# Will this change to a Trainium2 kernel pass its check?

The kernel runs 3 model parts in a row (unet, mamba780, pythia1b) on the 8 cores of one Trainium2 chip. It is written with Tile and Bass and kept as a source tree under src/, which a build step joins into one file. The check builds it, runs it in the instruction-level simulator with the race detector on, and compares the outputs with a reference. The source before the change passes.

## The change

~~~diff
--- a/src/common/exchange.py
+++ b/src/common/exchange.py
@@ -14,15 +14,11 @@
     def straight(piece, a, b):
         to_all(k, buf[:, 0:8, a:b], wide[:, a:b], "R p t -> S p R t", arrival(k, n, piece), local)
     k.pool.wait_ge(sem, value - 1)
-    if n == 2:
-        probe(k, "g2")
     straight("A", 0, cut)
     k.pool.wait_ge(sem, value)
     for h in range(2):
         to_all(k, buf[:, 8 + h, 0:width], fold[h : 32 * js : 2, :], "R (j c) t -> S (R c) (j t)", arrival(k, n, "F"), local, j=js)
     straight("B", cut, width)
-    if n == 2:
-        probe_wait(k, "g2")
 def engines(rank):
     mask = get_cc_xor_peer_info(rank, rank).peer_dma_mask
     return [e for e in range(16) if mask >> e & 1]
@@ -51,25 +47,6 @@
         r = arm.logical % CORES
         if r:
             k.pool.wait_ge(k.sem("p2p"), calls * len(engines(r)))
-            k.pool.wait_ge(k.sem("in.x"), 35)
-        else:
-            k.pool.nop()
-DBG = {"g2": [("in.x", 32), ("in.g", 16), ("in.v1", 32), ("in.v", 256), ("in.grp", 1), ("in.pe", 3), ("in.dv", 9)],
-       "p24": [("un.qa", 2), ("un.qd", 3), ("un.cv", 4), ("un.res", 2), ("un.sc", 6), ("un.mx", 12), ("un.st", 10)],
-       "po": [("mc.ac", 5), ("mc.pe", 5), ("mc.dv", 6), ("md.ac", 7), ("md.dv", 9), ("md.pe", 1), ("mf.pe", 5)]}
-def probe(k, name):
-    for arm in k.pool.switch_core_id(n=128):
-        r = arm.logical % CORES
-        if r == 0:
-            k.pool.nop()
-            continue
-        peer = get_cc_xor_peer_info(arm.logical, r)
-        k.pool.remote_sem_update(k.sem(DBG[name][r - 1][0]), k.sem("in.x"), peer.peer_pid, peer.peer_routing_id, 1 << engines(r)[0])
-def probe_wait(k, name):
-    for arm in k.pool.switch_core_id(n=128):
-        if arm.logical % CORES == 0:
-            for r in range(1, CORES):
-                k.pool.wait_ge(k.sem(DBG[name][r - 1][0]), DBG[name][r - 1][1] + 1)
         else:
             k.pool.nop()
 
--- a/src/mamba/output.py
+++ b/src/mamba/output.py
@@ -1,4 +1,4 @@
-from src.common.exchange import probe, probe_wait, to_all
+from src.common.exchange import to_all
 from src.common.kernel import ALU, AXIS, BF
 from src.common.roots import by_act
 from src.common.stream import RING, TURN, ring
@@ -39,10 +39,8 @@
     p.wait_ge(k.sem("mg.sq"), 1)
     to_all(k, s["ssg24"][:].unsqueeze(2), s["ssq"][128 - LAST : 128, 2:3], "R p i -> S p R i", here, sent)
     p.wait_ge(k.sem("mo.p24"), 1)
-    probe(k, "p24")
     for n in range(3):
         to_all(k, s["r24"][:, :, 512 * n : 512 * n + 512], s["p24"][32 * n : 32 * n + LAST, :], "R (h a) c -> S (R a) h c", here, sent, h=2)
-    probe_wait(k, "p24")
 def sum24(k, bank):
     s, pe, v, dv = k.sb, k.pe, k.dve, k.sem("mo.dv24")
     bank_s = bank[:, 12 * LAST : 13 * LAST]
--- a/src/mamba/rows.py
+++ b/src/mamba/rows.py
@@ -54,12 +54,10 @@
     for x in range(3 * j, 3 * j + 3):
         k.pool.wait_ge(*copied(k, x))
     src = k.sb["pb"][:, j] if j < 2 else k.sb["pb2"][:]
-    for n in range(3):
-        part = slice(512 * n, 512 * n + 512)
-        deal(k, k.sb["rb"][:, BLOCKS[j], part], src[:, part], "R (S a) c -> S (R a) c", k.sem(f"mr.r{j}"), k.sem("mr.l"))
+    deal(k, k.sb["rb"][:, BLOCKS[j]], src, "R (S a) c -> S (R a) c", k.sem(f"mr.r{j}"), k.sem("mr.l"))
 def finish(k, j, bank, *waits):
     s, pe, v, i = k.sb, k.pe, k.dve, BLOCKS[j]
-    for wait in ((k.sem(f"mr.r{j}"), 48), *waits):
+    for wait in ((k.sem(f"mr.r{j}"), 16), *waits):
         pe.wait_ge(*wait)
     for n in range(3):
         mm = pe.matmul(bank[32 * n : 32 * n + 32, :], s["pick"][:, 0:32], s["rb"][:, i, 512 * n : 512 * n + 512], tile_position=(0, 32 * n))
--- a/src/pythia/output.py
+++ b/src/pythia/output.py
@@ -1,4 +1,4 @@
-from src.common.exchange import deal, probe, probe_wait, to_all
+from src.common.exchange import deal, to_all
 from src.common.kernel import ALU, AXIS
 from src.common.stream import RING, TURN, ring
 from src.common.turn import columns, turn
@@ -31,9 +31,7 @@
     v.wait_ge(k.sem("po.pe"), 1)
     v.tensor_copy(s["po"][:].rearrange("p c t -> p (c t)"), bank[:, 0 : TOK * CHUNKS]).then_inc(dv, 1)
     p.wait_ge(dv, 3)
-    probe(k, "po")
     deal(k, s["rv"][:], s["po"][:].rearrange("p c t -> p (c t)"), "R p (S f) -> S p R f", k.sem("po.r"), k.sem("mg.l"))
-    probe_wait(k, "po")
 def reduce_dve(k):
     s, v, dv = k.sb, k.dve, k.sem("po.dv")
     v.wait_ge(k.sem("po.r"), 16)
--- a/src/pythia/plan.py
+++ b/src/pythia/plan.py
@@ -20,10 +20,6 @@
 L_VP, L_UP0, L_UP1, L_DN0, L_PO, L_DN1 = range(MAMBA_LOADS, MAMBA_LOADS + 6)
 def _thirds(dst, src, cuts):
     return [(dst[:, a:b], src[:, a:b]) for a, b in zip(cuts, cuts[1:])]
-def _columns(dst, src):
-    n = dst.shape[-1]
-    cuts = (0, n * 3 // 8, n * 11 // 16, n)
-    return [(dst[:, :, a:b], src[:, :, a:b]) for a, b in zip(cuts, cuts[1:])]
 def _rows(x):
     return x.rearrange("(k p) n -> p k n", p=128)
 def early(k):
@@ -34,11 +30,12 @@
 def values(k):
     return [_thirds(k.sb["vp"], k.ins["pythia1b_v_past"].rearrange("b o s e -> s (b o) e"), (0, 8, 16, 24))]
 def up(k, half):
-    chunks = slice(8 * half, 8 * half + 8)
-    return [_columns(k.sb["wup"][:, chunks], _rows(k.ins["pythia1b_w_up"])[:, chunks])]
+    cuts = (0, 3, 6, 8) if half == 0 else (8, 11, 14, 16)
+    return [_thirds(k.sb["wup"], _rows(k.ins["pythia1b_w_up"]), cuts)]
 def down(k, half):
-    chunks = slice(4 * half, 4 * half + 4)
-    return [_columns(k.sb["wdown"][:, chunks], _rows(k.ins["pythia1b_w_down"])[:, chunks])]
+    cuts = (0, 2, 3, 4) if half == 0 else (4, 6, 7, 8)
+    return [_thirds(k.sb["wdown"], _rows(k.ins["pythia1b_w_down"]), cuts)]
 def out(k):
-    return [_columns(k.sb["pwo"], _rows(k.ins["pythia1b_w_o"]))]
+    o, w = _rows(k.ins["pythia1b_w_o"]), k.sb["pwo"]
+    return [[(w[:, 0], o[:, 0]), (w[:, 1, 0:1024], o[:, 1, 0:1024]), (w[:, 1, 1024:2048], o[:, 1, 1024:2048])]]
 
--- a/src/schedule.py
+++ b/src/schedule.py
@@ -8,8 +8,12 @@
 from src.pythia import attention as p_attention, ffn, norm as p_norm, output as p_output, plan as pythia, prep as p_prep, qkv as p_qkv
 from src.unet import attention, conv, load, output, plan as unet
 from src.unet.config import TAPS
-def after_gather(k, n, eng=None):
-    (eng or k.sp).wait_ge(k.sem(f"agl{n}"), PIECES)
+def after_sends(k, n, *engs):
+    for eng in engs:
+        eng.wait_ge(k.sem(f"agl{n}"), PIECES)
+def after_gather(k, n, *engs):
+    for eng in engs:
+        eng.wait_ge(arrival(k, n, "B"), 16 * (n // 2 + 1))
 def unet_layer(k):
     load.dmas(k)
     stream.issue(k, unet.L_C1, unet.taps(k, 1, TAPS[:2]))
@@ -24,20 +28,20 @@
     prep.dmas(k)
     warm(k, 22, k.ps[7])
     conv.convolve1(k)
-    after_gather(k, 0)
+    after_sends(k, 0, k.sp, k.pool)
+    stream.issue_by(k.pool, k.sem("w.qkv"), pythia.attention(k, "k"))
     stream.issue(k, unet.L_C2, unet.taps(k, 2, TAPS) + q[:1])
     conv.block2(k)
-    after_gather(k, 1)
+    after_sends(k, 1, k.sp, k.act)
     stream.issue(k, unet.L_K, key[:1] + q[1:] + key[1:])
-    after_gather(k, 1, k.act)
     stream.issue_by(k.act, k.sem("w.v"), unet.value(k))
     stream.issue_by(k.act, k.sem("w.o"), unet.out(k))
     warm(k, 20, k.ps[0])
     conv.convolve2(k)
-    after_gather(k, 1, k.pool)
+    after_sends(k, 1, k.pool)
     stream.issue_by(k.pool, k.sem("w.qkv"), pythia.attention(k, "q"))
     conv.block3(k)
-    after_gather(k, 2)
+    after_gather(k, 2, k.sp)
     stream.issue(k, mamba.L_U, mamba.loads(k))
     stream.issue(k, pythia.L_KP, pythia.early(k))
     stream.issue(k, mamba.L_O, mamba.output_loads(k))
@@ -55,7 +59,7 @@
     p_prep.columns(k, k.ps[5])
     p_prep.keys(k, (k.ps[0], k.ps[1]), k.ps[7])
 def mamba_stream(k, y0):
-    after_gather(k, 4)
+    after_sends(k, 4, k.sp)
     stream.issue(k, pythia.L_VP, pythia.values(k) + pythia.up(k, 0) + pythia.up(k, 1))
     output.own_rows(k, y0)
     k.sp.wait_ge(k.sem("mj.pe"), 8)
@@ -88,7 +92,7 @@
     k.pool.wait_ge(k.sem("mj.pe"), 6)
     rows.residual(k)
     output.send_rows(k, y0)
-    stream.issue_by(k.pool, k.sem("w.qkv"), pythia.attention(k, "kv"))
+    stream.issue_by(k.pool, k.sem("w.qkv"), pythia.attention(k, "v"))
     rows.repeat(k)
     for x in (2, 3, 4):
         m_conv.taps(k, x)
@@ -200,7 +204,7 @@
     for n in range(5):
         k.pool.wait_ge(k.sem(f"agl{n}"), PIECES)
     k.pool.wait_ge(k.sem("mg.l"), 16 * 6)
-    k.pool.wait_ge(k.sem("mr.l"), 16 * 9)
+    k.pool.wait_ge(k.sem("mr.l"), 16 * 3)
     sends_done(k, 4)
 def store(k, out, dram):
     with k.tc.If(k.rank(k.sp) == 0):
~~~

## Review

The diff takes the probe calls and the probe block out of src/common/exchange.py, and replaces after_gather by a wait on arrival(k, n, "B") with the value 16 * (n // 2 + 1). What do arrival, the gather, to_all and deal do with semaphores, and who could meet that value?

~~~text
$ cat -n src/common/exchange.py | sed -n '1,80p'
1	from concourse.replica_groups import get_cc_xor_peer_info
2	from src.common.kernel import CORES
3	PIECES = 64
4	def to_all(k, dst, src, pattern, arrived, local, **sizes):
5	    return k.pool.remote_dma_broadcast_einops(dst, src, remote_sem=arrived, local_sem=local, repeat=pattern, sizes=sizes or None)
6	def deal(k, dst, src, pattern, arrived, local):
7	    return k.pool.remote_dma_broadcast_einops(dst, src, remote_sem=arrived, local_sem=local, rearrange=pattern)
8	def arrival(k, n, piece):
9	    return k.sem(f"ag{n % 2}{piece}")
10	def gather160(k, n, buf, wide, fold, cut, sem, value):
11	    width = wide.shape[1]
12	    js = width // 128
13	    local = k.sem(f"agl{n}")
14	    def straight(piece, a, b):
15	        to_all(k, buf[:, 0:8, a:b], wide[:, a:b], "R p t -> S p R t", arrival(k, n, piece), local)
16	    k.pool.wait_ge(sem, value - 1)
17	    if n == 2:
18	        probe(k, "g2")
19	    straight("A", 0, cut)
20	    k.pool.wait_ge(sem, value)
21	    for h in range(2):
22	        to_all(k, buf[:, 8 + h, 0:width], fold[h : 32 * js : 2, :], "R (j c) t -> S (R c) (j t)", arrival(k, n, "F"), local, j=js)
23	    straight("B", cut, width)
24	    if n == 2:
25	        probe_wait(k, "g2")
26	def engines(rank):
27	    mask = get_cc_xor_peer_info(rank, rank).peer_dma_mask
28	    return [e for e in range(16) if mask >> e & 1]
29	GAIN = sum(len(engines(r)) for r in range(1, CORES))
30	def to_rank0(k, moves, sem):
31	    for arm in k.pool.switch_core_id(n=128):
32	        r = arm.logical % CORES
33	        if r == 0:
34	            k.pool.nop()
35	            continue
36	        peer = get_cc_xor_peer_info(arm.logical, r)
37	        assert peer.peer_dma_mask == sum(1 << e for e in engines(r))
38	        todo = moves(r)
39	        for i, (dst, src) in enumerate(todo):
40	            mask = sum(1 << e for e in engines(r)[i :: len(todo)])
41	            k.pool.remote_dma(dst, src, k.sem(sem), k.sem("p2p"), peer.peer_pid, peer.peer_routing_id, mask)
42	def on_rank0_wait(k, sem, value, ready):
43	    for arm in k.pool.switch_core_id(n=128):
44	        if arm.logical % CORES == 0:
45	            k.pool.wait_ge(k.sem(sem), value)
46	        else:
47	            k.pool.nop()
48	    k.pool.nop().then_inc(k.sem(ready), 1)
49	def sends_done(k, calls):
50	    for arm in k.pool.switch_core_id(n=128):
51	        r = arm.logical % CORES
52	        if r:
53	            k.pool.wait_ge(k.sem("p2p"), calls * len(engines(r)))
54	            k.pool.wait_ge(k.sem("in.x"), 35)
55	        else:
56	            k.pool.nop()
57	DBG = {"g2": [("in.x", 32), ("in.g", 16), ("in.v1", 32), ("in.v", 256), ("in.grp", 1), ("in.pe", 3), ("in.dv", 9)],
58	       "p24": [("un.qa", 2), ("un.qd", 3), ("un.cv", 4), ("un.res", 2), ("un.sc", 6), ("un.mx", 12), ("un.st", 10)],
59	       "po": [("mc.ac", 5), ("mc.pe", 5), ("mc.dv", 6), ("md.ac", 7), ("md.dv", 9), ("md.pe", 1), ("mf.pe", 5)]}
60	def probe(k, name):
61	    for arm in k.pool.switch_core_id(n=128):
62	        r = arm.logical % CORES
63	        if r == 0:
64	            k.pool.nop()
65	            continue
66	        peer = get_cc_xor_peer_info(arm.logical, r)
67	        k.pool.remote_sem_update(k.sem(DBG[name][r - 1][0]), k.sem("in.x"), peer.peer_pid, peer.peer_routing_id, 1 << engines(r)[0])
68	def probe_wait(k, name):
69	    for arm in k.pool.switch_core_id(n=128):
70	        if arm.logical % CORES == 0:
71	            for r in range(1, CORES):
72	                k.pool.wait_ge(k.sem(DBG[name][r - 1][0]), DBG[name][r - 1][1] + 1)
73	        else:
74	            k.pool.nop()
~~~

Arrival semaphores are shared by gathers of equal parity (src/common/exchange.py line 9), and the probes made rank 0 wait for one increment from each other rank; those lines show no reader of arrivals. Which lines of src wait on arrival, agl, gather160, the mr semaphores, and the tiles rb, pb and pb2 named in the diff?

~~~text
$ grep -rnE 'arrival\(|gather160|agl|mr\.|"rb"|"pb2?"|after_gather|PIECES|own_rows|send_rows' src
src/mamba/norm.py:11:            eng.wait_ge(arrival(k, GATHER, piece), value)
src/mamba/rows.py:10:    deal(k, s["rx"][:, :, 0:1280], s["xt"][:, 0:3], "R (S a) i c -> S a i (R c)", k.sem("mr.x"), k.sem("mg.l"))
src/mamba/rows.py:12:    k.pool.wait_ge(k.sem("mr.x"), 16)
src/mamba/rows.py:13:    k.pool.tensor_copy(k.sb["rx"][:, :, 1280:CH], k.sb["rx"][:, :, 0:256]).then_inc(k.sem("mr.dup"), 1)
src/mamba/rows.py:16:    for wait in ((k.sem("mr.dup"), 1), *waits):
src/mamba/rows.py:20:    mm.then_inc(k.sem("mr.sp"), 1)
src/mamba/rows.py:21:    k.act.wait_ge(k.sem("mr.sp"), j + 1)
src/mamba/rows.py:22:    k.act.copy(s["rxs"][:, i], bank[0:96, :]).then_inc(k.sem("mr.rx"), 1)
src/mamba/rows.py:28:        deal(k, k.sb["ssr"][32 * n : 32 * n + ROWS], k.sb["ssq"][:], "R (S a) i -> S a R i", k.sem("mr.s"), k.sem("mg.l"))
src/mamba/rows.py:30:    v, dv, rs = k.dve, k.sem("mr.dv"), k.sb["rs"][:]
src/mamba/rows.py:31:    v.wait_ge(k.sem("mr.s"), 48)
src/mamba/rows.py:36:    by_pool(k, rs).then_inc(k.sem("mr.pool"), 1)
src/mamba/rows.py:38:    return k.sem(f"mr.e{WHO[x]}"), WHO[: x + 1].count(WHO[x])
src/mamba/rows.py:45:    mm.then_inc(k.sem("mr.pe"), 1)
src/mamba/rows.py:49:    dst = (k.sb["pb"][:, j] if j < 2 else k.sb["pb2"][:])[:, 512 * n : 512 * n + 512]
src/mamba/rows.py:50:    eng.wait_ge(k.sem("mr.pe"), x + 1)
src/mamba/rows.py:56:    src = k.sb["pb"][:, j] if j < 2 else k.sb["pb2"][:]
src/mamba/rows.py:59:        deal(k, k.sb["rb"][:, BLOCKS[j], part], src[:, part], "R (S a) c -> S (R a) c", k.sem(f"mr.r{j}"), k.sem("mr.l"))
src/mamba/rows.py:62:    for wait in ((k.sem(f"mr.r{j}"), 48), *waits):
src/mamba/rows.py:65:        mm = pe.matmul(bank[32 * n : 32 * n + 32, :], s["pick"][:, 0:32], s["rb"][:, i, 512 * n : 512 * n + 512], tile_position=(0, 32 * n))
src/mamba/rows.py:66:    mm.then_inc(k.sem("mr.fin"), 1)
src/mamba/rows.py:67:    for wait in ((k.sem("mr.fin"), j + 1), (k.sem("mr.pool"), 1), (k.sem("mr.rx"), 3)):
src/mamba/rows.py:69:    v.scalar_tensor_tensor(s["yb"][0:96, i], bank[0:96, :], s["rs"][:, i : i + 1], s["rxs"][:, i], ALU.mult, ALU.add).then_inc(k.sem("mr.y"), 1)
src/mamba/rows.py:74:    k.pool.wait_ge(k.sem("mr.y"), j + 1)
src/mamba/rows.py:75:    k.act.wait_ge(k.sem("mr.y"), j + 1)
src/mamba/plan.py:11:PLAN += pack("UG", 0, [("rx", (ROWS, 3, CH), BF), ("r24", (96, 2, CH), BF), ("link", (P, 384), BF), ("put2", (P, 2, 128), BF), ("pb", (P, 2, CH), BF),
src/mamba/plan.py:15:PLAN += pack("MA", 7680, [("rb", (P, 3, CH), BF)])
src/mamba/plan.py:30:PLAN += pack("UG", 12288, [("pb2", (P, CH), BF)])
src/schedule.py:3:from src.common.exchange import GAIN, PIECES, arrival, on_rank0_wait, sends_done
src/schedule.py:11:def after_gather(k, n, eng=None):
src/schedule.py:12:    (eng or k.sp).wait_ge(k.sem(f"agl{n}"), PIECES)
src/schedule.py:23:    k.act.wait_ge(arrival(k, 0, "B"), 16)
src/schedule.py:27:    after_gather(k, 0)
src/schedule.py:30:    after_gather(k, 1)
src/schedule.py:32:    after_gather(k, 1, k.act)
src/schedule.py:37:    after_gather(k, 1, k.pool)
src/schedule.py:40:    after_gather(k, 2)
src/schedule.py:44:    after_gather(k, 2, k.pool)
src/schedule.py:58:    after_gather(k, 4)
src/schedule.py:60:    output.own_rows(k, y0)
(65 lines in all)
~~~

In src/schedule.py, what stands ahead on each engine at the hunks around lines 8 to 62?

~~~text
$ cat -n src/schedule.py | sed -n '9,88p'
9	from src.unet import attention, conv, load, output, plan as unet
10	from src.unet.config import TAPS
11	def after_gather(k, n, eng=None):
12	    (eng or k.sp).wait_ge(k.sem(f"agl{n}"), PIECES)
13	def unet_layer(k):
14	    load.dmas(k)
15	    stream.issue(k, unet.L_C1, unet.taps(k, 1, TAPS[:2]))
16	    q, key = unet.query_key(k, "q"), unet.query_key(k, "k")
17	    load.turn(k)
18	    prep.columns_begin(k)
19	    rows.squares_begin(k)
20	    prep.masks(k)
21	    conv.block1(k)
22	    load.late_dmas(k)
23	    k.act.wait_ge(arrival(k, 0, "B"), 16)
24	    prep.dmas(k)
25	    warm(k, 22, k.ps[7])
26	    conv.convolve1(k)
27	    after_gather(k, 0)
28	    stream.issue(k, unet.L_C2, unet.taps(k, 2, TAPS) + q[:1])
29	    conv.block2(k)
30	    after_gather(k, 1)
31	    stream.issue(k, unet.L_K, key[:1] + q[1:] + key[1:])
32	    after_gather(k, 1, k.act)
33	    stream.issue_by(k.act, k.sem("w.v"), unet.value(k))
34	    stream.issue_by(k.act, k.sem("w.o"), unet.out(k))
35	    warm(k, 20, k.ps[0])
36	    conv.convolve2(k)
37	    after_gather(k, 1, k.pool)
38	    stream.issue_by(k.pool, k.sem("w.qkv"), pythia.attention(k, "q"))
39	    conv.block3(k)
40	    after_gather(k, 2)
41	    stream.issue(k, mamba.L_U, mamba.loads(k))
42	    stream.issue(k, pythia.L_KP, pythia.early(k))
43	    stream.issue(k, mamba.L_O, mamba.output_loads(k))
44	    after_gather(k, 2, k.pool)
45	    stream.issue_by(k.pool, k.sem("w.dt"), mamba.dt_loads(k))
46	    prep.columns(k, k.ps[7])
47	    prep.diagonals(k)
48	    warm(k, 18, k.ps[5])
49	    attention.run(k, p_prep.dmas)
50	    conv.send(k, 3, "gB")
51	    prep.gains(k)
52	    k.pe.wait_ge(k.sem("un.h"), 8)
53	    warm(k, 14, k.ps[5])
54	    output.project(k)
55	    p_prep.columns(k, k.ps[5])
56	    p_prep.keys(k, (k.ps[0], k.ps[1]), k.ps[7])
57	def mamba_stream(k, y0):
58	    after_gather(k, 4)
59	    stream.issue(k, pythia.L_VP, pythia.values(k) + pythia.up(k, 0) + pythia.up(k, 1))
60	    output.own_rows(k, y0)
61	    k.sp.wait_ge(k.sem("mj.pe"), 8)
62	    stream.issue(k, pythia.L_DN0, pythia.down(k, 0))
63	def mamba_layer(k, y0):
64	    b = k.ps
65	    k.pe.wait_ge(k.sem("pk.ac"), 6)
66	    output.turn_rows(k)
67	    norm.squares(k)
68	    proj.first(k, (b[3], b[1], b[2]))
69	    proj.dt(k, b[0])
70	    norm.sums(k, b[7])
71	    proj.channels(k, b[4], 128)
72	    decay.steps(k, b[0])
73	    proj.channels(k, b[5], 256)
74	    decay.cumulate(k, b[0])
75	    decay.fades(k, 0, b[7])
76	    norm.spread(k, b[6])
77	    m_conv.pad(k)
78	    decay.fades(k, 1, b[0])
79	    for x in (2, 0, 1, 3, 4):
80	        m_conv.scale(k, x)
81	    decay.fades(k, 2, b[7])
82	    m_conv.taps(k, 0)
83	    decay.fades(k, 3, b[0])
84	    m_conv.taps(k, 1)
85	    decay.fades(k, 4, b[7])
86	    proj.gate(k, b[6], 2, "mn.dv", 2)
87	    gate.copy_z(k, 2, b[6])
88	    k.pool.wait_ge(k.sem("mj.pe"), 6)
~~~

The listing shows pb and pb2 in UG, rb in MA, and two lines, 40 and 44 of src/schedule.py, calling after_gather(k, 2). The diff also issues attention(k, "k") before conv.block2. What do src/pythia/plan.py's packs, attention and the weight loads say of address, pieces and size?

~~~text
$ cat -n src/pythia/plan.py | sed -n '1,48p'
1	from src.common.arena import pack
2	from src.common.kernel import BF, F32, P
3	from src.mamba.plan import L_KP, LOADS as MAMBA_LOADS
4	from src.pythia.config import CHUNKS, HEAD, NROWS, OWN, TOK, UP
5	PLAN = pack("PK", 0, [("kT", (P, 2, TOK, 128), BF), ("pwq", (P, CHUNKS, HEAD), BF), ("pwk", (P, CHUNKS, HEAD), BF), ("pwv", (P, CHUNKS, HEAD), BF),
6	                      ("vp", (P, TOK, HEAD), BF)])
7	PLAN += pack("MA", 0, [("kp", (P, TOK, HEAD), BF)])
8	PLAN += pack("UW", 0, [("wup", (P, CHUNKS, 128 * UP), BF)])
9	PLAN += [("wdown", (P, UP, 2048), BF, "MW", 0), ("pwo", (P, 2, 2048), BF, "MW", 32768)]
10	PLAN += pack("SPARE", 3584, [("prow", (NROWS, 128), BF), ("pcol", (P, NROWS), F32), ("rot", (64, 64), BF)])
11	PLAN += pack("UA", 1280, [("y2row", (TOK, 2048), BF)])
12	PLAN += pack("UA", 6400, [
13	    ("xT", (P, CHUNKS, TOK), BF), ("ha", (P, CHUNKS, TOK), BF), ("hm", (P, CHUNKS, TOK), BF), ("pgain", (P, 4, CHUNKS, TOK), BF), ("pt1", (P, CHUNKS, TOK), BF),
14	    ("xf", (P, OWN, TOK), F32), ("xsq", (P, OWN, TOK), BF), ("xh", (P, OWN, TOK), BF), ("rsb", (P, TOK), F32), ("lnm", (P, TOK), F32), ("lnr", (P, TOK), F32),
15	    ("dgs", (TOK, TOK), F32), ("qk", (P, 2, 2, TOK), BF), ("vT", (P, 2, TOK), F32), ("prod", (P, 2, TOK), F32), ("sS", (P, TOK), F32),
16	    ("pe1", (TOK, 130), BF), ("pT", (P, TOK), BF), ("dg2", (TOK, 2, TOK), F32), ("rp", (P, 2, TOK), F32), ("mixT", (P, 2, TOK), BF),
17	    ("upb", (P, UP, TOK), F32), ("hid", (P, UP, TOK), BF), ("eye8", (P, 128), BF)])
18	PLAN += pack("MA", 0, [("rv", (P, 8, 2 * TOK), F32), ("po", (P, CHUNKS, TOK), F32), ("ysl", (P, 2, TOK), F32),
19	                          ("y2s", (TOK, HEAD), BF), ("smx", (TOK, 4), F32)])
20	L_VP, L_UP0, L_UP1, L_DN0, L_PO, L_DN1 = range(MAMBA_LOADS, MAMBA_LOADS + 6)
21	def _thirds(dst, src, cuts):
22	    return [(dst[:, a:b], src[:, a:b]) for a, b in zip(cuts, cuts[1:])]
23	def _columns(dst, src):
24	    n = dst.shape[-1]
25	    cuts = (0, n * 3 // 8, n * 11 // 16, n)
26	    return [(dst[:, :, a:b], src[:, :, a:b]) for a, b in zip(cuts, cuts[1:])]
27	def _rows(x):
28	    return x.rearrange("(k p) n -> p k n", p=128)
29	def early(k):
30	    past = k.ins["pythia1b_k_past"].rearrange("b o s e -> s (b o) e")
31	    return [_thirds(k.sb["kp"], past, (0, 8, 16, 24))]
32	def attention(k, names):
33	    return [(k.sb[f"pw{x}"][:], _rows(k.ins[f"pythia1b_w_{x}"])) for x in names]
34	def values(k):
35	    return [_thirds(k.sb["vp"], k.ins["pythia1b_v_past"].rearrange("b o s e -> s (b o) e"), (0, 8, 16, 24))]
36	def up(k, half):
37	    chunks = slice(8 * half, 8 * half + 8)
38	    return [_columns(k.sb["wup"][:, chunks], _rows(k.ins["pythia1b_w_up"])[:, chunks])]
39	def down(k, half):
40	    chunks = slice(4 * half, 4 * half + 4)
41	    return [_columns(k.sb["wdown"][:, chunks], _rows(k.ins["pythia1b_w_down"])[:, chunks])]
42	def out(k):
43	    return [_columns(k.sb["pwo"], _rows(k.ins["pythia1b_w_o"]))]
~~~

The diff places after_sends(k, 0, k.sp, k.pool) ahead of conv.block2. For the w.qkv counts and the regions, which lines of src wait on w.qkv, name the key weight tiles, or place a pack at any offset?

~~~text
$ grep -rnE 'w\.qkv|pack\(|"wqkv"|"wk"|"pwk"|def issue|def ring|in\.x|wait_arrival|def attention' src
src/mamba/plan.py:7:PLAN = pack("CONST", 4096, [("tri", (P, 128), F32), ("ones_f", (P, 128), F32), ("mask4", (P, 512), BF), ("mask_f", (P, 512), F32)])
src/mamba/plan.py:8:PLAN += pack("MW", 0, [("wub", (P, KC, WIDTH), BF), ("wz", (P, KC, MINE), BF), ("wdt", (P, KC, HEADS), BF)])
src/mamba/plan.py:9:PLAN += pack("CONST", 1632, [("tri_bf", (P, 128), BF), ("dah", (P, 18), BF), ("dal", (P, 18), BF), ("gT24", (P, 3, 32), BF)])
src/mamba/plan.py:10:PLAN += pack("MO", 0, [("wor", (P, 3, CH), BF)])
src/mamba/plan.py:11:PLAN += pack("UG", 0, [("rx", (ROWS, 3, CH), BF), ("r24", (96, 2, CH), BF), ("link", (P, 384), BF), ("put2", (P, 2, 128), BF), ("pb", (P, 2, CH), BF),
src/mamba/plan.py:13:PLAN += pack("UG", 9216, [("yb", (P, 3, 512), BF)])
src/mamba/plan.py:14:PLAN += pack("UG", 15360, [("p24", (96, 512), BF)])
src/mamba/plan.py:15:PLAN += pack("MA", 7680, [("rb", (P, 3, CH), BF)])
src/mamba/plan.py:16:PLAN += pack("UA", 6400, [
src/mamba/plan.py:19:PLAN += pack("UA", 19456, [("wcol", (P, 10), BF), ("pick", (P, 80), BF)])
src/mamba/plan.py:20:PLAN += pack("UA", 2560, [("xrow", (LAST, CH), BF), ("xres", (P, 12, LAST), BF)])
src/mamba/plan.py:21:PLAN += pack("MA", 0, [("sq", (P, CHUNKS, 384), BF)])
src/mamba/plan.py:22:PLAN += pack("MA", 0, [("sz", (P, 3, MINE), BF), ("mg", (P, 3, MINE), BF), ("gT", (P, 3, 384), BF), ("sqj", (P, MINE), BF)])
src/mamba/plan.py:23:PLAN += pack("MA", 7680, [("Rb", (P, 384), F32), ("uS", (P, 5, 392), BF), ("valT", (P, 3, 384), BF), ("putT", (P, 384), BF), ("getT", (P, 384), BF)])
src/mamba/plan.py:24:PLAN += pack("MA", 16992, [
src/mamba/plan.py:30:PLAN += pack("UG", 12288, [("pb2", (P, CH), BF)])
src/mamba/plan.py:31:PLAN += pack("MA", 16992, [("rxs", (96, 3, 512), BF)])
src/pythia/plan.py:5:PLAN = pack("PK", 0, [("kT", (P, 2, TOK, 128), BF), ("pwq", (P, CHUNKS, HEAD), BF), ("pwk", (P, CHUNKS, HEAD), BF), ("pwv", (P, CHUNKS, HEAD), BF),
src/pythia/plan.py:7:PLAN += pack("MA", 0, [("kp", (P, TOK, HEAD), BF)])
src/pythia/plan.py:8:PLAN += pack("UW", 0, [("wup", (P, CHUNKS, 128 * UP), BF)])
src/pythia/plan.py:10:PLAN += pack("SPARE", 3584, [("prow", (NROWS, 128), BF), ("pcol", (P, NROWS), F32), ("rot", (64, 64), BF)])
src/pythia/plan.py:11:PLAN += pack("UA", 1280, [("y2row", (TOK, 2048), BF)])
src/pythia/plan.py:12:PLAN += pack("UA", 6400, [
src/pythia/plan.py:18:PLAN += pack("MA", 0, [("rv", (P, 8, 2 * TOK), F32), ("po", (P, CHUNKS, TOK), F32), ("ysl", (P, 2, TOK), F32),
src/pythia/plan.py:32:def attention(k, names):
src/pythia/qkv.py:3:WEIGHTS = ("pwq", "pwk", "pwv")
src/pythia/qkv.py:8:    pe.wait_ge(k.sem("w.qkv"), 16 * 3)
src/schedule.py:38:    stream.issue_by(k.pool, k.sem("w.qkv"), pythia.attention(k, "q"))
src/schedule.py:91:    stream.issue_by(k.pool, k.sem("w.qkv"), pythia.attention(k, "kv"))
src/common/arena.py:10:def pack(region, byte, tensors):
src/common/stream.py:3:def ring(k, i):
src/common/stream.py:7:def issue(k, first, loads):
src/common/stream.py:14:def issue_by(eng, sem, parts):
src/common/exchange.py:54:            k.pool.wait_ge(k.sem("in.x"), 35)
src/common/exchange.py:57:DBG = {"g2": [("in.x", 32), ("in.g", 16), ("in.v1", 32), ("in.v", 256), ("in.grp", 1), ("in.pe", 3), ("in.dv", 9)],
src/common/exchange.py:67:        k.pool.remote_sem_update(k.sem(DBG[name][r - 1][0]), k.sem("in.x"), peer.peer_pid, peer.peer_routing_id, 1 << engines(r)[0])
src/unet/plan.py:13:    ("wk", (P, CHUNKS, 192), BF, "UW", 23040),
src/unet/load.py:11:    s, ins, ld = k.sb, k.ins, k.sem("in.x")
src/unet/load.py:43:    ld, dv, tp = k.sem("in.x"), k.sem("in.dv"), k.sem("in.pe")
src/unet/qkv.py:12:        for bank, name in ((0, "wq"), (1, "wk"))])
(41 lines in all)
~~~

The w.qkv wait in src/pythia/qkv.py line 8 needs 48 and the three issues of one weight each still give three parts; pwk lies in PK after kT and pwq. These lines do not place region PK. Where does arena place PK relative to the other regions?

~~~text
$ cat -n src/common/arena.py | sed -n '1,60p'
1	from contextlib import contextmanager
2	from src.common.kernel import BF, F32, P
3	BASE, END = 16640, 229344
4	SIZES = dict(CONST=8192, UW=33280, UG=23040, UA=19968, MO=9216, PK=49152, MA=27648, MW=29696, YT=7680, SPARE=4832)
5	START, _at = {}, BASE
6	for _name, _size in SIZES.items():
7	    START[_name] = _at
8	    _at += _size
9	assert _at <= END and not any(x % 256 for x in START.values()), START
10	def pack(region, byte, tensors):
11	    rows = []
12	    for name, shape, dtype in tensors:
13	        size = 2 if dtype == BF else 4
14	        for n in shape[1:]:
15	            size *= n
16	        rows.append((name, shape, dtype, region, byte))
17	        byte += (size + 31) // 32 * 32
18	    assert byte <= SIZES[region], (region, name, byte)
19	    return rows
20	def place(k, plan):
21	    for name, shape, dtype, region, byte in plan:
22	        k.sb[name] = k.nc.alloc_sbuf_tensor_at(name, list(shape), dtype, offset=START[region] + byte)
23	def banks(k):
24	    for i in range(8):
25	        k.ps[i] = k.nc.alloc_psum_tensor(f"bank{i}", [P, 512], F32)
26	@contextmanager
27	def section(k, name, ready=(), engines=("pe", "act", "dve", "pool", "sp")):
28	    k.sb.touched, k.ps.touched, done = frozenset(), frozenset(), {}
29	    with k.tc.tile_critical(name=name, done=done):
30	        yield
31	        tiles = [t[:] for t in (*(k.sb[n] for n in sorted(k.sb.touched)), *(k.ps[i] for i in sorted(k.ps.touched)))]
32	        for e in engines:
33	            fin = k.sem(f"{name}.{e}")
34	            getattr(k, e).nop().then_inc(fin, 1)
35	            done[(fin, 1)] = tiles
36	        for sem, tensors in ready:
37	            done[(k.sem(sem), 1)] = [t[:] for t in tensors]
~~~

Nothing printed shows the ring counts yet. The diff replaces _columns by _thirds in up and down and by a written-out list in out, and moves the w.qkv issue of pwk; how do issue and issue_by count the pieces and choose the queue?

~~~text
$ cat -n src/common/stream.py | sed -n '1,30p'
1	RING = 8
2	TURN = 48
3	def ring(k, i):
4	    return k.sem(f"w{i % RING}")
5	def loaded(k, i):
6	    return ring(k, i), TURN * (i // RING + 1)
7	def issue(k, first, loads):
8	    for i, parts in enumerate(loads, first):
9	        assert len(parts) == 3
10	        if i >= RING:
11	            k.sp.wait_ge(ring(k, i), TURN * (i // RING))
12	        for dst, src in parts:
13	            k.sp.dma_start(out=dst, in_=src).then_inc(ring(k, i), 16)
14	def issue_by(eng, sem, parts):
15	    for dst, src in parts:
16	        eng.dma_start(out=dst, in_=src).then_inc(sem, 16)
~~~

The two waits on arrival among the 40 printed lines of 65 are in src/mamba/norm.py line 11 and src/schedule.py line 23; the diff adds waits for the value 32 on the semaphore of gather 2. What do docs say of a wait that a later broadcast's increments can also meet, and of size limits?

~~~text
$ grep -rnE '[Bb]roadcast_einops|remote_sem|semaphore race|sem.*race|overshoot|remote_dma_broadcast' docs
(library or docs, not printed)
~~~

src/common/stream.py counts three parts per ring load, and src/common/arena.py shows PK as its own region. Those lines do not name every tenant. Which unet tiles lie at MW, MO, MA and PK, where the loads after gather 2 and the early pwk load write?

~~~text
$ cat -n src/unet/plan.py | sed -n '1,62p'
1	from concourse import bass
2	from src.common.kernel import BF, F32, P
3	from src.unet.config import CHUNKS, MINE, POS
4	PLAN = [
5	    ("eye", (P, 128), F32, "CONST", 0),
6	    ("groups", (P, 512), BF, "CONST", 512),
7	    ("groups_f", (P, 512), F32, "UA", 14944),
8	    ("eye_bf", (P, 128), BF, "CONST", 2560),
9	    ("ones_bf", (P, 128), BF, "CONST", 2816),
10	    ("wc1", (P, CHUNKS, 3, MINE), BF, "UW", 0),
11	    ("wc2", (P, CHUNKS, 3, MINE), BF, "UW", 9600),
12	    ("wq", (P, CHUNKS, 192), BF, "UW", 19200),
13	    ("wk", (P, CHUNKS, 192), BF, "UW", 23040),
14	    ("wv", (P, CHUNKS, MINE), BF, "UW", 26880),
15	    ("wo", (P, CHUNKS, MINE), BF, "UW", 30080),
16	    ("gA", (P, CHUNKS, POS), BF, "UG", 0),
17	    ("gB", (P, CHUNKS, POS), BF, "UG", 10240),
18	    ("xt", (P, 4, MINE), BF, "UA", 0),
19	    ("x0", (P, 512), BF, "UA", 1280),
20	    ("x1", (P, 128), BF, "UA", 2304),
21	    ("xn0", (P, 512), F32, "UA", 2560),
22	    ("xn1", (P, 128), F32, "UA", 4608),
23	    ("h0", (P, 512), BF, "UA", 5120),
24	    ("h1", (P, 128), BF, "UA", 6144),
25	    ("vrow", (16, MINE), BF, "UA", 6400),
26	    ("vrow4", (16, 128), BF, "UA", 6720),
27	    ("vec", (P, 11, 2), F32, "UA", 6976),
28	    ("gn_st", (P, 12), F32, "UA", 7072),
29	    ("gn_mv", (P, 4), F32, "UA", 7136),
30	    ("gn_gm", (P, 4), F32, "UA", 7168),
31	    ("gn_hi", (P, 4), BF, "CONST", 1536),
32	    ("gn_lo", (P, 4), BF, "CONST", 1568),
33	    ("gn_ms", (P, 2), F32, "CONST", 1600),
34	    ("gn_sc", (P, 2), F32, "UA", 7200),
35	    ("gn_bi", (P, 2), F32, "UA", 7232),
36	    ("brow", (4, 128), BF, "UA", 7264),
37	    ("brv", (1, MINE), BF, "UA", 7520),
38	    ("bcol", (P, 4), F32, "UA", 7840),
39	    ("bvb", (P, MINE), F32, "UA", 7872),
40	    ("q0", (P, 512), BF, "UA", 8512),
41	    ("k0", (P, 512), BF, "UA", 9536),
42	    ("qs", (P, 256), BF, "UA", 10560),
43	    ("ks", (P, 512), BF, "UA", 11072),
44	    ("v0", (P, 4, MINE), BF, "UA", 12096),
45	    ("negm", (P, 3, 4), BF, "UA", 13376),
46	    ("mrow", (P, 512), BF, "UA", 13408),
47	    ("mrowc", (P, 256), BF, "UA", 14432),
48	    ("rec0", (P, 512), F32, "UA", 14944),
49	    ("rec1", (P, 128), F32, "UA", 16992),
50	    ("inv64", (P, 128), BF, "CONST", 3072),
51	    ("warm", (P, 512), BF, "MA", 26496),
52	    ("neghalf", (P, 128), F32, "CONST", 3456),
53	    ("pt", (P, 2, 4, 512), BF, "UG", 0),
54	    ("ptc", (P, 4, 512), BF, "MA", 12288),
55	    ("yT", (P, CHUNKS, 384), BF, "YT", 0),
56	]
57	L_C1, L_C2, L_Q, L_K, L_QS, L_KS = 0, 2, 5, 6, 7, 8
58	LOADS = 9
59	def _rows(dst, src):
60	    by = src.rearrange("(r q) n -> r q n", q=160)
61	    return [(dst[:, 0:8], src.rearrange("(r q) n -> q r n", q=160)[0:128])] + [(dst[:, 8 + h], by[:, 128 + h : 160 : 2]) for h in range(2)]
62	def taps(k, c, js):
~~~

The page search in docs gave no rule on broadcast counts. It pointed to lines in 02-tile.md on releases. In lib, where do the broadcast's docstring and the race detector state the arrival count and when two senders' increments may meet one wait?

~~~text
$ grep -rnE 'def remote_dma_broadcast|remote_dma_broadcast_einops|[Ss]emaphore race|sem_race|remote_sem.*(increment|receiv|count)|earlier (broadcast|transfer)' lib/concourse
(library or docs, not printed)
~~~

UNet tiles at MW, MO and PK are absent from the printed plan, and MA holds only warm and ptc; lib pointed to bass.py line 811 and bass_core_rust.pyi lines 284 and 556. The local-send wait for gather 2 on sp and pool is dropped: which lines send, write or read its likely sources x0, x1, h0 and h1, and who writes after?

~~~text
$ grep -rnE '"(x0|x1|h0|h1)"|gather160|def (send|block[123]|columns|diagonals|gains|receive|project)\(|arrival\(|arrival|pool\.wait_ge\(|"(gA|gB|pt|ptc)"' src/unet
src/unet/output.py:1:from src.common.exchange import gather160, to_rank0
src/unet/output.py:6:def project(k):
src/unet/output.py:7:    v, s, o, y, g, w, vec = k.dve, k.sb, k.sem("un.o"), k.sem("un.y"), k.sb["gB"], k.sb["wo"], k.sb["vec"]
src/unet/output.py:12:    v.scalar_tensor_tensor(s["x0"][:], k.ps[2][:], vec[:, BO, 0:1], s["xn0"][:], ALU.add, ALU.add).then_inc(y, 1)
src/unet/output.py:14:    v.scalar_tensor_tensor(s["x1"][:], k.ps[3][:, 0:128], vec[:, BO, 1:2], s["xn1"][:], ALU.add, ALU.add).then_inc(y, 1)
src/unet/output.py:15:    gather160(k, 4, s["yT"], s["x0"][:, 0:384], s["x1"], CUT, y, 2)
src/unet/output.py:20:    turn(k, zip(columns(bank, 5), [*columns(s["x0"][:], 4), s["x1"][:]])).then_inc(o, 1)
src/unet/output.py:30:    k.pool.wait_ge(k.sem("un.y"), 4)
src/unet/plan.py:16:    ("gA", (P, CHUNKS, POS), BF, "UG", 0),
src/unet/plan.py:17:    ("gB", (P, CHUNKS, POS), BF, "UG", 10240),
src/unet/plan.py:19:    ("x0", (P, 512), BF, "UA", 1280),
src/unet/plan.py:20:    ("x1", (P, 128), BF, "UA", 2304),
src/unet/plan.py:23:    ("h0", (P, 512), BF, "UA", 5120),
src/unet/plan.py:24:    ("h1", (P, 128), BF, "UA", 6144),
src/unet/plan.py:53:    ("pt", (P, 2, 4, 512), BF, "UG", 0),
src/unet/plan.py:54:    ("ptc", (P, 4, 512), BF, "MA", 12288),
src/unet/conv.py:1:from src.common.exchange import PIECES, arrival, gather160
src/unet/conv.py:18:    pe.wait_ge(arrival(k, c, "A"), 16)
src/unet/conv.py:20:    pe.wait_ge(arrival(k, c, "F"), 32)
src/unet/conv.py:22:    pe.wait_ge(arrival(k, c, "B"), 16)
src/unet/conv.py:38:    a.activation(s["h0"][:], src0, func, bias=s["gn_bi"][:, 0:1], scale=s["gn_sc"][:, 0:1]).then_inc(h, 1)
src/unet/conv.py:40:    a.activation(s["h1"][:], src1, func, bias=s["gn_bi"][:, 1:2], scale=s["gn_sc"][:, 1:2]).then_inc(h, 1)
src/unet/conv.py:41:def send(k, n, buf):
src/unet/conv.py:42:    gather160(k, n, k.sb[buf], k.sb["h0"][:], k.sb["h1"], CUT, k.sem("un.h"), 2 * n + 2)
src/unet/conv.py:43:def block1(k):
src/unet/conv.py:52:    a.copy(s["x0"][:], wide)
src/unet/conv.py:53:    a.copy(s["x1"][:], fold)
src/unet/conv.py:55:    send(k, 0, "gA")
src/unet/conv.py:58:    convolve(k, 0, k.sb["wc1"], ready, k.sb["gA"], k.ps[4], k.ps[5], load.vectors)
src/unet/conv.py:59:def block2(k):
src/unet/conv.py:68:    send(k, 1, "gB")
src/unet/conv.py:70:    convolve(k, 1, k.sb["wc2"], [loaded(k, L_C2 + n) for n in range(3)], k.sb["gB"], k.ps[2], k.ps[3])
src/unet/conv.py:71:def block3(k):
src/unet/conv.py:74:    for a, (out, bank, x) in enumerate((("xn0", k.ps[2][:], "x0"), ("xn1", k.ps[3][:, 0:128], "x1"))):
src/unet/conv.py:81:    send(k, 2, "gA")
src/unet/attention.py:62:        a.activation(s["pt"][:, i, rt], k.ps[b][:], ACT.Exp).then_inc(ex, 1)
src/unet/attention.py:75:        a.activation(s["ptc"][:, 2 * pair : 2 * pair + 2, 256 * half : 256 * half + 256], src, ACT.Exp).then_inc(ex, 1)
src/unet/attention.py:83:            mm = k.pe.matmul(k.ps[bank][64 * head : 64 * head + 64, :], val, k.sb["pt"][:, head, rt], start=(rt == 0), stop=(rt == 3),
src/unet/attention.py:92:                mm = k.pe.matmul(k.ps[bank][32 * j : 32 * j + 32, 0:128], val, k.sb["ptc"][:, rt, 128 * j : 128 * j + 128],
src/unet/attention.py:97:    rec, mixed, sums, h = (("rec0", k.ps[0][:], k.ps[1][:], "h0"), ("rec1", k.ps[6][:, 0:128], k.ps[7][:, 0:128], "h1"))[i]
(44 lines in all)
~~~

The diff sends the whole of each pb row in a single broadcast, and the search in lib gave bass_core_rust.pyi line 284 for the call's stub. What size limit and arrival count does that text give?

~~~text
$ cat -n lib/concourse/bass_core_rust.pyi | sed -n '284,363p'
(library or docs, not printed)
~~~

The look at src/unet showed h0 and h1 as gather sources (conv.py line 42) and attention.py line 97 naming h0 and h1, but not the wait before that write. The signature at bass_core_rust.pyi line 284 gives no size limit or arrival count. Both stay open.

## Verdict

1. The change removes the probes, merges three row broadcasts, recuts weight loads, moves pwk earlier and replaces the local-send wait for gather 2 by an arrival wait.
2. Counts: each ring load keeps three parts (stream.py 9-13). w.qkv gets 16 from each of k, q and v; qkv.py line 8 waits for 48. One row broadcast gives 16, and the mr.l total is 16 * 3.
3. Memory: PK, MW and MO are separate regions in arena.py, and no tile in lines 4-56 of src/unet/plan.py lies there, so the early pwk load meets no printed UNet tile.
4. Probes: each sender sent to its peer, only rank 0 waited, and the in.x total of 35 goes with the three sends. Ranks 1 to 7 had no such wait, so needed order likely comes from arrivals.
5. Gather 2 waits for 32 on ag0B, which gathers 0, 2 and 4 share. Gather 4 can only add later; it likely needs gather 3 from each core, sent by pool after its own wait for 32. The sp wait can be passed over 32, likely without harm. This stays open.
6. Weightiest, open: h0 and h1 are sources of gather 2 and attention.py line 97 names them for a later use. The wait that covers the send's reads was not seen; it likely stands in conv.py or attention.py. The size limit of a 1536-column broadcast is also open.

Forecast: passes.

## The check

~~~text
tile_stack_unet_mamba780_pythia1b.py: 39 modules, 1865 lines
Relative error of output 0 in the simulator: 2.766e-03
Relative error of output 1 in the simulator: 4.697e-03
Relative error of output 2 in the simulator: 5.477e-03
1 passed
~~~

## What the pass rests on

The changed kernel passed, with relative errors up to 5.477e-03. The weightiest open item was the order between writes of h0 and h1 and the local reads of gather 2. Does src/unet/conv.py hold a wait on a local-send semaphore ahead of the activations at lines 38 and 40?

~~~text
$ cat -n src/unet/conv.py | sed -n '1,80p'
1	from src.common.exchange import PIECES, arrival, gather160
2	from src.common.groupnorm import DVE_STEPS, combine, moments, moments_both
3	from src.common.kernel import ACT, ALU, BF
4	from src.common.stream import loaded
5	from src.unet.config import B1, B2, BA, CHUNKS, CUT, G1, G2, GA, POS, S1, S2, TAPS, ZERO
6	from src.unet import load
7	from src.unet.plan import L_C1, L_C2
8	def convolve(k, c, w, ready, g, wide, fold, between=None):
9	    pe, cv = k.pe, k.sem("un.cv")
10	    def taps(chunks, a, b, begin, end):
11	        for n, j in enumerate(TAPS):
12	            lo, hi = max(a, 1 - j), min(b, POS + 1 - j)
13	            pe.wait_ge(*ready[n])
14	            for ch in chunks:
15	                mm = pe.matmul(wide[:, lo:hi], w[:, ch, j, 0:128], g[:, ch, lo + j - 1 : hi + j - 1], start=(begin and n + ch == 0),
16	                               stop=(end and n == 2 and ch == 7), skip_group_check=True)
17	        return mm
18	    pe.wait_ge(arrival(k, c, "A"), 16)
19	    taps(range(8), 0, CUT - 1, True, False)
20	    pe.wait_ge(arrival(k, c, "F"), 32)
21	    taps((8, 9), 0, POS, False, False)
22	    pe.wait_ge(arrival(k, c, "B"), 16)
23	    taps(range(8), CUT - 1, POS, False, True).then_inc(cv, 1)
24	    if between:
25	        between(k)
26	    for n, j in enumerate(TAPS):
27	        for ch in range(CHUNKS):
28	            for q in range(4):
29	                lo, hi = max(128 * q, 1 - j), min(128 * q + 128, POS + 1 - j)
30	                mm = pe.matmul(fold[32 * q : 32 * q + 32, lo - 128 * q : hi - 128 * q], w[:, ch, j, 128:160], g[:, ch, lo + j - 1 : hi + j - 1],
31	                               start=(n + ch == 0), stop=(n == 2 and ch == CHUNKS - 1), tile_position=(0, 32 * q))
32	    mm.then_inc(cv, 1)
33	def activate(k, n, src0, src1, func):
34	    s, a, h = k.sb, k.act, k.sem("un.h")
35	    if n:
36	        a.wait_ge(k.sem(f"agl{n - 1}"), PIECES)
37	    a.wait_ge(k.sem("gn.dv"), DVE_STEPS * n + 19)
38	    a.activation(s["h0"][:], src0, func, bias=s["gn_bi"][:, 0:1], scale=s["gn_sc"][:, 0:1]).then_inc(h, 1)
39	    a.wait_ge(k.sem("gn.dv"), DVE_STEPS * n + 20)
40	    a.activation(s["h1"][:], src1, func, bias=s["gn_bi"][:, 1:2], scale=s["gn_sc"][:, 1:2]).then_inc(h, 1)
41	def send(k, n, buf):
42	    gather160(k, n, k.sb[buf], k.sb["h0"][:], k.sb["h1"], CUT, k.sem("un.h"), 2 * n + 2)
43	def block1(k):
44	    s, vec, v, a = k.sb, k.sb["vec"], k.dve, k.act
45	    wide, fold = k.ps[0][:].bitcast(BF)[:, 0:512], k.ps[1][:].bitcast(BF)[:, 0:128]
46	    v.wait_ge(k.sem("in.pe"), 1)
47	    k.pe.wait_ge(k.sem("in.grp"), 1)
48	    moments_both(k, 0, wide, fold)
49	    load.first_vectors(k)
50	    combine(k, 0, vec[:, G1], vec[:, B1], vec[:, ZERO])
51	    a.wait_ge(k.sem("gn.dv"), 2)
52	    a.copy(s["x0"][:], wide)
53	    a.copy(s["x1"][:], fold)
54	    activate(k, 0, wide, fold, ACT.Silu)
55	    send(k, 0, "gA")
56	def convolve1(k):
57	    ready = [loaded(k, L_C1), loaded(k, L_C1 + 1), (k.sem("w.c1"), 48)]
58	    convolve(k, 0, k.sb["wc1"], ready, k.sb["gA"], k.ps[4], k.ps[5], load.vectors)
59	def block2(k):
60	    vec, v, cv = k.sb["vec"], k.dve, k.sem("un.cv")
61	    wide, fold = k.ps[4][:], k.ps[5][:, 0:128]
62	    v.wait_ge(k.sem("in.dv"), 9)
63	    for a, src in enumerate((wide, fold)):
64	        v.wait_ge(cv, 1 + a)
65	        moments(k, 1, a, src, vec[:, S1])
66	    combine(k, 1, vec[:, G2], vec[:, B2], vec[:, S1])
67	    activate(k, 1, wide, fold, ACT.Silu)
68	    send(k, 1, "gB")
69	def convolve2(k):
70	    convolve(k, 1, k.sb["wc2"], [loaded(k, L_C2 + n) for n in range(3)], k.sb["gB"], k.ps[2], k.ps[3])
71	def block3(k):
72	    s, vec, v, cv, dv = k.sb, k.sb["vec"], k.dve, k.sem("un.cv"), k.sem("un.res")
73	    v.wait_ge(k.sem("un.h"), 2)
74	    for a, (out, bank, x) in enumerate((("xn0", k.ps[2][:], "x0"), ("xn1", k.ps[3][:, 0:128], "x1"))):
75	        v.wait_ge(cv, 3 + a)
76	        v.scalar_tensor_tensor(s[out][:], bank, vec[:, S2, a : a + 1], s[x][:], ALU.add, ALU.add).then_inc(dv, 1)
77	        v.wait_ge(dv, 1 + a)
78	        moments(k, 2, a, s[out][:], vec[:, ZERO])
79	    combine(k, 2, vec[:, GA], vec[:, BA], vec[:, ZERO])
80	    activate(k, 2, s["xn0"][:], s["xn1"][:], ACT.Identity)
~~~

The earlier listing showed attention.py line 97 naming h0 and h1 for a use after gather 2, without its wait. Which wait stands in src/unet/attention.py ahead of the write at that place, and what semaphore does it use?

~~~text
$ cat -n src/unet/attention.py | sed -n '78,130p'
78	    if rt == 0:
79	        k.pe.wait_ge(k.sem("un.mx"), 12)
80	    for bank in (0, 1):
81	        for head in range(2):
82	            val = k.sb["ones_bf"][:, 0:64] if bank else k.sb["v0"][:, rt, 64 * head : 64 * head + 64]
83	            mm = k.pe.matmul(k.ps[bank][64 * head : 64 * head + 64, :], val, k.sb["pt"][:, head, rt], start=(rt == 0), stop=(rt == 3),
84	                             tile_position=(0, 64 * head))
85	    if rt == 3:
86	        mm.then_inc(k.sem("un.st"), 1)
87	def mix_shared(k):
88	    k.pe.wait_ge(k.sem("un.ex"), 14)
89	    for rt in range(4):
90	        for bank, val in ((6, k.sb["v0"][:, rt, 128:160]), (7, k.sb["ones_bf"][:, 0:32])):
91	            for j in range(4):
92	                mm = k.pe.matmul(k.ps[bank][32 * j : 32 * j + 32, 0:128], val, k.sb["ptc"][:, rt, 128 * j : 128 * j + 128],
93	                                 start=(rt == 0), stop=(rt == 3), tile_position=(0, 32 * j))
94	    mm.then_inc(k.sem("un.st"), 1)
95	def normalize(k, i):
96	    a, v, s = k.act, k.dve, k.sb
97	    rec, mixed, sums, h = (("rec0", k.ps[0][:], k.ps[1][:], "h0"), ("rec1", k.ps[6][:, 0:128], k.ps[7][:, 0:128], "h1"))[i]
98	    ln = k.sem("un.ln")
99	    a.wait_ge(k.sem("un.st"), 9 + i)
100	    a.activation(s[rec][:], sums, ACT.Ln).then_inc(ln, 1)
101	    a.wait_ge(ln, 1 + 2 * i)
102	    a.activation(s[rec][:], s[rec][:], ACT.Exp, scale=-1.0).then_inc(ln, 1)
103	    v.wait_ge(ln, 2 + 2 * i)
104	    if i == 0:
105	        v.wait_ge(k.sem("agl2"), PIECES)
106	    v.tensor_tensor(s[h][:], mixed, s[rec][:], ALU.mult).then_inc(k.sem("un.h"), 1)
107	def run(k, act_gap):
108	    load_table(k, EXP_LN)
109	    qkv.query_key(k)
110	    qkv.shared_query(k)
111	    qkv.evacuate(k, act_gap)
112	    score(k, 0)
113	    score(k, 1)
114	    qkv.shared_key(k)
115	    score(k, 2)
116	    qkv.value(k, (0, 1))
117	    score(k, 3)
118	    qkv.value(k, (2, 3))
119	    for t in range(4):
120	        maximum(k, t)
121	    qkv.evacuate_value(k)
122	    score(k, 4)
123	    minus_max(k, k.ps[0], ((0, 0, range(4)), (64, 1, range(4))), 8)
124	    k.act.wait_ge(k.sem("un.st"), 1)
125	    k.act.copy(k.sb["mrow"][:], k.ps[0][:]).then_inc(k.sem("un.ex"), 1)
126	    own(k, 0)
127	    own(k, 1)
128	    score(k, 5)
129	    maximum(k, 4)
130	    maximum(k, 5)
~~~

The diff changes src/mamba/rows.py lines 54 to 62 to one broadcast of each pb row with a wait for 16. What orders the copies into pb, the send, and the read of rb by the matmuls in the changed file?

~~~text
$ cat -n src/mamba/rows.py | sed -n '36,76p'
36	    by_pool(k, rs).then_inc(k.sem("mr.pool"), 1)
37	def copied(k, x):
38	    return k.sem(f"mr.e{WHO[x]}"), WHO[: x + 1].count(WHO[x])
39	def partial_pe(k, x, bank, *waits):
40	    s, pe, i, n = k.sb, k.pe, BLOCKS[x // 3], x % 3
41	    for wait in ((k.sem("mg.t"), 2 + x // 3), *waits):
42	        pe.wait_ge(*wait)
43	    for m in range(3):
44	        mm = pe.matmul(bank[:], s["gT"][:, m, 128 * i : 128 * i + 128], s["wor"][:, m, 512 * n : 512 * n + 512], start=(m == 0), stop=(m == 2))
45	    mm.then_inc(k.sem("mr.pe"), 1)
46	def copy(k, x, bank):
47	    j, n = x // 3, x % 3
48	    eng = {"a": k.act, "d": k.dve}[WHO[x]]
49	    dst = (k.sb["pb"][:, j] if j < 2 else k.sb["pb2"][:])[:, 512 * n : 512 * n + 512]
50	    eng.wait_ge(k.sem("mr.pe"), x + 1)
51	    (eng.copy if WHO[x] == "a" else eng.tensor_copy)(dst, bank[:]).then_inc(copied(k, x)[0], 1)
52	def partial_send(k, j):
53	    k.pool.wait_ge(k.sem("mg.r24"), 64)
54	    for x in range(3 * j, 3 * j + 3):
55	        k.pool.wait_ge(*copied(k, x))
56	    src = k.sb["pb"][:, j] if j < 2 else k.sb["pb2"][:]
57	    deal(k, k.sb["rb"][:, BLOCKS[j]], src, "R (S a) c -> S (R a) c", k.sem(f"mr.r{j}"), k.sem("mr.l"))
58	def finish(k, j, bank, *waits):
59	    s, pe, v, i = k.sb, k.pe, k.dve, BLOCKS[j]
60	    for wait in ((k.sem(f"mr.r{j}"), 16), *waits):
61	        pe.wait_ge(*wait)
62	    for n in range(3):
63	        mm = pe.matmul(bank[32 * n : 32 * n + 32, :], s["pick"][:, 0:32], s["rb"][:, i, 512 * n : 512 * n + 512], tile_position=(0, 32 * n))
64	    mm.then_inc(k.sem("mr.fin"), 1)
65	    for wait in ((k.sem("mr.fin"), j + 1), (k.sem("mr.pool"), 1), (k.sem("mr.rx"), 3)):
66	        v.wait_ge(*wait)
67	    v.scalar_tensor_tensor(s["yb"][0:96, i], bank[0:96, :], s["rs"][:, i : i + 1], s["rxs"][:, i], ALU.mult, ALU.add).then_inc(k.sem("mr.y"), 1)
68	def send(k, dram, j):
69	    out = dram.rearrange("(s a) c -> s a c", s=8)
70	    def moves(r):
71	        return [(out[r, :, 512 * n : 512 * n + 512], k.sb["yb"][32 * n : 32 * n + ROWS, BLOCKS[j]]) for n in range(3)]
72	    k.pool.wait_ge(k.sem("mr.y"), j + 1)
73	    k.act.wait_ge(k.sem("mr.y"), j + 1)
74	    for dst, src in moves(0):
75	        k.act.dma_start(out=dst, in_=src).then_inc(k.sem(f"mo.own{j}"), 16)
76	    to_rank0(k, moves, f"mo.rows{j}")
~~~

conv.py line 36 orders act behind agl{n-1}, attention.py lines 104 and 105 order dve behind agl2, and rows.py line 53 orders pool behind mg.r24. The change drops the agl2 waits on sp and pool in unet_layer. Does the kernel fail when the dve wait for agl2 goes too?

Gather 2 reads h0 and h1 locally, and its completed reads raise agl2 to 64. DVE overwrites the same h0 in normalize(k, 0), at attention.py line 106. With the sp and pool waits for agl2 replaced by waits for arrival B, the wait at lines 104 and 105 is what was read there to keep the write behind the sends. An arrival on this core does not show that reads for other cores have ended. Without the wait, the race detector should report the write of h0 against a gather 2 read.

~~~diff
--- a/src/unet/attention.py
+++ b/src/unet/attention.py
@@ -101,8 +101,6 @@
     a.wait_ge(ln, 1 + 2 * i)
     a.activation(s[rec][:], s[rec][:], ACT.Exp, scale=-1.0).then_inc(ln, 1)
     v.wait_ge(ln, 2 + 2 * i)
-    if i == 0:
-        v.wait_ge(k.sem("agl2"), PIECES)
     v.tensor_tensor(s[h][:], mixed, s[rec][:], ALU.mult).then_inc(k.sem("un.h"), 1)
 def run(k, act_gap):
     load_table(k, EXP_LN)
~~~

The check should fail with a RaceCondition in which the DVE write of h0 in attention.py meets the local read by a gather 2 broadcast, since nothing then orders the write after that read.

~~~text
tile_stack_unet_mamba780_pythia1b.py: 39 modules, 1863 lines
E   concourse.bass_interp.WorkerRaceCondition: Worker process crashed during simulation: 1 (exit code 1), 2 (exit code 1), 3 (exit code 1), 4 (exit code 1), 5 (exit code 1), 6 (exit code 1), 7 (exit code 1), 8 (exit code 1)
E   Worker 1 raised bass_rust.RaceCondition: Single-core race (core 0)
E   WRITE(timed_kernel/h0_112) without proper synchronization with prior op READ(timed_kernel/h0_112) that updates agl2 to 16, but this WRITE only waited on agl2 >= 0. The prior op reads the source of core 0's remote-DMA group 8: 6 of 8 directions arrived; core 0 semaphore 117: arrival value 18, this WRITE is ordered after 32; core 5 semaphore 117: arrival value 30, this WRITE is ordered after 16; core 6 semaphore 117: arrival value 30, this WRITE is ordered after 16; core 4 semaphore 117: arrival value 30, this WRITE is ordered after 16; core 7 semaphore 117: arrival value 32, this WRITE is ordered after 16; core 1 semaphore 117: arrival value 30, this WRITE is ordered after 16 (semaphore values counted in increments since the start of the program).
E   Prior Instruction I-989 :  PL RemoteDMABroadcastHostgenTriggerAnt wait:S[un_h]>=5 out=[dt.bfloat16@timed_kernel/gA_105_set:[[5120, 128], [512, 8], [1, 256]]] in=[dt.bfloat16@timed_kernel/h0_112_set:[[512, 128], [1, 256]]] contiguous_bytes=512 remote_sem=117 remote_sem_name=ag0A local_sem_update=SyncUpdate(sync_type='semaphore', id=137, ant_name='agl2', update_mode='sem-add-imm', update_value=16, update_reg=None) src_stride_d=0 src_stride_i=262144 src_stride_j=0 dst_stride_s=1024 dst_stride_i=262144 dst_stride_j=0 dim_i=128 dim_j=1 dst_shared=False cce=0 cce_dtype=0 replica_group_size=8 port_peer_only=False  layer=timed_kernel
E   Current Instruction I-1394 : DVE TensorTensor wait:S[un_ln]>=2 out=[dt.bfloat16@timed_kernel/h0_112_set:[[512, 128], [1, 512]]] in=[dt.float32@bank0_set:[[512, 128], [1, 512]], dt.float32@timed_kernel/rec0_137_set:[[512, 128], [1, 512]]] op=AluOpType.mult  update:S[un_h]++1 layer=timed_kernel
E   Prior READ AP: PhysicalAccessPattern(ap=[[512, 128], [1, 256]], offset=0, dtype=dt.bfloat16, dynamic_ap_info=None, memref='timed_kernel/h0_112', memsetref='timed_kernel/h0_112_set', shape_register=None, bass_ap=None)
E   Current WRITE AP: PhysicalAccessPattern(ap=[[512, 128], [1, 512]], offset=0, dtype=dt.bfloat16, dynamic_ap_info=None, memref='timed_kernel/h0_112', memsetref='timed_kernel/h0_112_set', shape_register=None, bass_ap=None)
E   Shadow view of prior READ:99
E   Shadow view of current WRITE:98
E   Prior Instruction Traceback:
E     File "test_sim_stack_unet_mamba780_pythia1b.py", line 1161, in test_tile_stack_unet_mamba780_pythia1b
E       _rtest()
E     File "test_sim_stack_unet_mamba780_pythia1b.py", line 867, in test_tile_stack_unet_mamba780_pythia1b
E       _ret = tile_stack_unet_mamba780_pythia1b_kernel(tc, ins, outs)
E     File "src/main.py:9, in tile_stack_unet_mamba780_pythia1b_kernel
E       schedule__run(common_kernel__Kernel(tc, ins, outs))
E     File "src/schedule.py:220, in schedule__run
E       schedule__unet_layer(k)
E     File "src/schedule.py:43, in schedule__unet_layer
E       unet_conv__block3(k)
E     File "src/unet/conv.py:81, in unet_conv__block3
E       unet_conv__send(k, 2, "gA")
E     File "src/unet/conv.py:42, in unet_conv__send
E       common_exchange__gather160(k, n, k.sb[buf], k.sb["h0"][:], k.sb["h1"], unet_config__CUT, k.sem("un.h"), 2 * n + 2)
E     File "src/common/exchange.py:17, in common_exchange__gather160
E       straight("A", 0, cut)
E     File "src/common/exchange.py:15, in straight
E       common_exchange__to_all(k, buf[:, 0:8, a:b], wide[:, a:b], "R p t -> S p R t", common_exchange__arrival(k, n, piece), local)
E     File "src/common/exchange.py:5, in common_exchange__to_all
E       return k.pool.remote_dma_broadcast_einops(dst, src, remote_sem=arrived, local_sem=local, repeat=pattern, sizes=sizes or None)
E     File "concourse/bass.py", line 830, in remote_dma_broadcast_einops
E   Current Instruction Traceback:
E     File "test_sim_stack_unet_mamba780_pythia1b.py", line 1161, in test_tile_stack_unet_mamba780_pythia1b
E       _rtest()
E     File "test_sim_stack_unet_mamba780_pythia1b.py", line 867, in test_tile_stack_unet_mamba780_pythia1b
E       _ret = tile_stack_unet_mamba780_pythia1b_kernel(tc, ins, outs)
E     File "src/main.py:9, in tile_stack_unet_mamba780_pythia1b_kernel
E       schedule__run(common_kernel__Kernel(tc, ins, outs))
E     File "src/schedule.py:220, in schedule__run
...
E     File "src/unet/attention.py:104, in unet_attention__normalize
E       v.tensor_tensor(s[h][:], mixed, s[rec][:], common_kernel__ALU.mult).then_inc(k.sem("un.h"), 1)
E   caused by RuntimeError: in instruction I-1394: OpDebugInfo(OpDebugInfoData { op_name: None, tensorizer_id: None, filename: Some("tile_stack_unet_mamba780_pythia1b.py"), lineno: Some(1316), bass_funcname: Some("unet_attention__normalize"), kernel_name: Some("test_tile_stack_unet_mamba780_pythia1b:timed_kernel"), 
E   (The other workers' errors are in this exception's `raised`, and on stderr.)
1 failed
~~~

## Why

In unet_layer of src/schedule.py the change replaces the sp and pool waits for agl2 by waits for 32 on ag0B. DVE keeps its own wait for agl2 at 64 in normalize, src/unet/attention.py lines 104 and 105, before it overwrites h0, a source of gather 2. The changed kernel passed. With that DVE wait alone removed, the check failed with a RaceCondition: the write of h0 against the read by gather 2's piece A broadcast, which updates agl2. The runs do not isolate the removed probes, the single row broadcast with its wait for 16, the earlier pwk load or the recut weight loads. In these runs, the overwrite of h0 by DVE held with DVE's own wait for agl2 ahead of it and raced with that wait removed.

Read before the verdict: src/common/exchange.py:1-80, src/schedule.py:9-88, src/pythia/plan.py:1-48, src/common/arena.py:1-60, src/common/stream.py:1-30, src/unet/plan.py:1-62, lib/concourse/bass_core_rust.pyi:284-363.
